# Will this change to a Trainium2 kernel pass its check?

The kernel runs 3 model parts in a row (ast, sdxl, stablelm) on the 8 cores of one Trainium2 chip. It is written with Tile and Bass and kept as a source tree under src/, which a build step joins into one file. The check builds it, runs it in the instruction-level simulator with the race detector on, and compares the outputs with a reference. The source before the change passes.

## The change

~~~diff
--- a/src/common/attend.py
+++ b/src/common/attend.py
@@ -6,10 +6,12 @@
     att = Attention(k, heads, p)
     k.stream.window(window, p.got["v"])
     def after_unit(u):
-        k.dve.wait(nc.gpsimd, k.dve.at)
+        k.act.wait(nc.gpsimd, k.act.at)
         ex.send("mix", mix_plan(heads, u, p.mixT, p.mix_in))
-    ready_qk = [p.got["k"], p.got["q"], (k.pool, p.ones), (k.act, k.act.at)]
-    ex.sent("mix").wait(nc.vector, ex.sent("mix").at)
+    for tally, mark in p.got["k"]:
+        tally.wait(nc.gpsimd, mark)
+    ready_qk = p.got["k"] + [p.got["q"], (k.pool, p.ones), (k.act, k.act.at)]
+    ex.sent("mix").wait(nc.scalar, ex.sent("mix").at)
     if filler:
         filler()
     k.warm(10, k.arena.banks[7])
@@ -37,12 +39,14 @@
                 self.score(*s)
                 self.k.warm(warm, self.a_bank)
             del steps[:n]
-        scores(8, warm=1)
+        scores(6, warm=1)
         self.row(0)
+        scores(2)
         lag = None
         for u in range(last + 1):
             for j in range(3):
                 self.probs(u, j)
+                scores(1 if (u, j) > (0, 0) else 3)
                 if lag is not None:
                     self.values(*lag)
                 lag = (u, j)
@@ -50,7 +54,7 @@
                     self.turn(u - 1)
                 if j == 1 and u < last:
                     self.row(u + 1)
-                scores(4 if (u, j) == (0, 0) else 2)
+                scores(1)
         self.values(*lag)
         self.turn(last)
     def score(self, u, tb, half):
@@ -143,10 +147,10 @@
         out, mixn = self.r_bank.ap.bitcast(BF16)[rows], self.mixn[u % 2]
         for tb in range(3):
             ins = nc.tensor.transpose(out[:, tb * P : (tb + 1) * P], mixn.ap[:, tb, :], k.ident[:])
-        k.pe.wait(nc.vector, k.pe.tick(ins))
+        k.pe.wait(nc.scalar, k.pe.tick(ins))
         mixn.give(k.pe)
         at = self.h.mix_col(slot) + (q0 - 2 * slot * UNIT)
-        k.dve.tick(nc.vector.tensor_copy(self.mixT[rows, at : at + UNIT], out[:, :UNIT]))
-        self.r_bank.give(k.dve)
+        k.act.tick(nc.scalar.copy(self.mixT[rows, at : at + UNIT], out[:, :UNIT]))
+        self.r_bank.give(k.act)
         self.after_unit(u)
 
--- a/src/common/consts.py
+++ b/src/common/consts.py
@@ -21,10 +21,11 @@
         self.total = total
         self.rows = k.arena.put(f"{name}_rows", [P, P], BF16, rows_at)
         self.cols = k.arena.put(f"{name}_cols", [P, total], F32, offset)
-    def load(self):
+    def load(self, queue, keys=None):
         for key, src in self.parts:
-            at, n = self.first[key], src.shape[-1] // P
-            self.k.side(self.name, self.rows[at : at + n, :], src.rearrange("(n p) -> n p", p=P), self.k.nc.scalar)
+            if keys is None or key in keys:
+                at, n = self.first[key], src.shape[-1] // P
+                self.k.side(self.name, self.rows[at : at + n, :], src.rearrange("(n p) -> n p", p=P), queue)
     def turn(self, bank):
         k, nc = self.k, self.k.nc
         k.loaded(self.name, nc.tensor)
--- a/src/common/qkv.py
+++ b/src/common/qkv.py
@@ -10,6 +10,10 @@
     for name, out, mine in (("k", p.kT, banks[0:2]), ("q", p.qT, banks[2:4])):
         channel_blocks(k, s, name, out, mine)
         plan = k_plan(s.heads, p.kT, p.K) if name == "k" else q_plan(s.heads, p.qT, p.Q)
+        if name == "k":
+            k.exchange.send(name, plan, ends=lambda d: f"k{d}")
+            p.got[name] = [k.exchange.got(f"k{d}", 1) for d in range(8)]
+            continue
         k.exchange.send(name, plan)
         p.got[name] = k.exchange.got(name, 8)
     for n, (entry, col, at, cols) in enumerate(s.pieces):
--- a/src/schedule.py
+++ b/src/schedule.py
@@ -24,12 +24,12 @@
     q = lm_plan.Plan(k, s)
     with section(k, "ast", also=(y0_all,)):
         k.stream.add(stream_order(k, a, s, q))
-        a.cols.load()
         k.stream.window(2)
-        k.loaded("ast_cols", nc.sync)
+        a.cols.load(nc.sync, ("g_a", "b_a", "b_k"))
+        a.cols.load(nc.scalar, ("b_q", "g_m", "b_m", "b_up"))
         k.stream.window(30)
-        s.cols.load()
-        q.cols.load()
+        s.cols.load(nc.scalar)
+        q.cols.load(nc.scalar)
         q.load_angles(k)
         q.load_table(k)
         k.start_warm()
~~~

## Review

The change moves the mix copy to the scalar engine, splits the K exchange into eight ends and loads the ast columns on two queues. The question here is how src/common/attend.py orders scores, row, probs, values and turn today.

~~~text
$ cat -n src/common/attend.py | sed -n '1,80p'
1	from src.common.dims import ACTF, ALU, AXIS, BF16, HEAD, P, SCALE, UNIT
2	from src.common.heads import mix_plan
3	V_COLS = HEAD + 2
4	def attend(k, p, heads, window, filler=None):
5	    ex, nc = k.exchange, k.nc
6	    att = Attention(k, heads, p)
7	    k.stream.window(window, p.got["v"])
8	    def after_unit(u):
9	        k.dve.wait(nc.gpsimd, k.dve.at)
10	        ex.send("mix", mix_plan(heads, u, p.mixT, p.mix_in))
11	    ready_qk = [p.got["k"], p.got["q"], (k.pool, p.ones), (k.act, k.act.at)]
12	    ex.sent("mix").wait(nc.vector, ex.sent("mix").at)
13	    if filler:
14	        filler()
15	    k.warm(10, k.arena.banks[7])
16	    att.run(ready_qk, [p.got["v"]], after_unit)
17	    p.got["mix"] = ex.got("mix", 8 * heads.slots)
18	    nc.scalar.preload_act_table(ACTF.Gelu_apprx_tanh)
19	    k.warm(8, k.arena.banks[5])
20	class Attention:
21	    def __init__(self, k, heads, p):
22	        self.k, self.h = k, heads
23	        self.Q, self.K, self.V, self.mixT, self.PT, self.mixn = p.Q, p.K, p.V, p.mixT, p.PT, p.mixn
24	        b = k.arena.banks
25	        self.s_banks, self.t_banks, self.a_bank, self.r_bank = b[0:2], [b[2:4], b[4:6]], b[6], b[7]
26	        self.nm2, self.nmb, self.recs = p.maxima
27	        self.row_marks, self.t_marks, self.norm_marks = {}, {}, {}
28	    def run(self, ready_qk, ready_v, after_unit):
29	        nc = self.k.nc
30	        self.ready_v, self.after_unit = ready_v, after_unit
31	        for tally, mark in ready_qk:
32	            tally.wait(nc.tensor, mark)
33	        last = len(self.h.units) - 1
34	        steps = [(u, tb, half) for u in range(last + 1) for tb in range(3) for half in range(2)]
35	        def scores(n, warm=0):
36	            for s in steps[:n]:
37	                self.score(*s)
38	                self.k.warm(warm, self.a_bank)
39	            del steps[:n]
40	        scores(8, warm=1)
41	        self.row(0)
42	        lag = None
43	        for u in range(last + 1):
44	            for j in range(3):
45	                self.probs(u, j)
46	                if lag is not None:
47	                    self.values(*lag)
48	                lag = (u, j)
49	                if j == 1 and u > 0:
50	                    self.turn(u - 1)
51	                if j == 1 and u < last:
52	                    self.row(u + 1)
53	                scores(4 if (u, j) == (0, 0) else 2)
54	        self.values(*lag)
55	        self.turn(last)
56	    def score(self, u, tb, half):
57	        k, nc = self.k, self.k.nc
58	        slot, q0, _ = self.h.units[u]
59	        bank = self.s_banks[half]
60	        bank.claim(nc.tensor)
61	        q = self.Q[:, q0 + tb * P : q0 + (tb + 1) * P]
62	        m = k.pe.tick(nc.tensor.matmul(bank.ap[:, :UNIT], lhsT=q, rhs=self.K[:, slot, half * UNIT : (half + 1) * UNIT], start=True, stop=True))
63	        k.pe.wait(nc.vector, m)
64	        k.dve.tick(nc.vector.tensor_reduce(self.nm2[:, u % 2, tb, half : half + 1], bank.ap[:, :UNIT], axis=AXIS.X, op=ALU.max, negate=True))
65	        bank.give(k.dve)
66	        if (tb, half) == (2, 1):
67	            k.dve.wait(nc.vector, k.dve.at)
68	            if u >= 2:
69	                k.pe.wait(nc.vector, self.row_marks[u - 2][0])
70	            nm = self.nm2[:, u % 2]
71	            k.dve.tick(nc.vector.tensor_tensor(self.nmb[:, u % 2, 0:3], nm[:, :, 0], nm[:, :, 1], op=ALU.min))
72	            self.row_marks[u] = [None, k.dve.at]
73	    def row(self, u):
74	        k, nc = self.k, self.k.nc
75	        _, q0, _ = self.h.units[u]
76	        k.dve.wait(nc.tensor, self.row_marks[u][1])
77	        self.r_bank.claim(nc.tensor)
78	        out = self.r_bank.ap[HEAD : HEAD + 1]
79	        for tb in range(3):
80	            ins = nc.tensor.matmul(out[:, tb * P : (tb + 1) * P], lhsT=self.nmb[:, u % 2, tb : tb + 1], rhs=k.ident[:], start=True, stop=True)
~~~

The lines show score, row and the run loop; row(0) waits on row_marks[0], and score 8 lies ahead of it in the old order. What do the rest of row, probs, values and turn claim, wait for and give?

~~~text
$ cat -n src/common/attend.py | sed -n '80,157p'
80	            ins = nc.tensor.matmul(out[:, tb * P : (tb + 1) * P], lhsT=self.nmb[:, u % 2, tb : tb + 1], rhs=k.ident[:], start=True, stop=True)
81	        m = self.row_marks[u][0] = k.pe.tick(ins)
82	        k.pe.wait(nc.scalar, m)
83	        self.row_marks[u][1] = k.act.tick(nc.scalar.copy(self.Q[HEAD : HEAD + 1, q0 : q0 + UNIT], out[:, :UNIT]))
84	        self.r_bank.give(k.act)
85	    def probs(self, u, j):
86	        k, nc = self.k, self.k.nc
87	        slot, q0, _ = self.h.units[u]
88	        if j == 0:
89	            k.act.wait(nc.tensor, self.row_marks[u][1])
90	        pair = self.t_banks[(3 * u + j) % 2]
91	        for i, bank in enumerate(pair):
92	            bank.claim(nc.tensor)
93	            keys = self.K[:, slot, (2 * j + i) * P : (2 * j + i + 1) * P]
94	            ins = nc.tensor.matmul(bank.ap[:, :UNIT], lhsT=keys, rhs=self.Q[:, q0 : q0 + UNIT], start=True, stop=True)
95	        k.pe.wait(nc.scalar, k.pe.tick(ins))
96	        first = 2 + 2 * ((3 * u + j) % 2)
97	        src = k.arena.psum[:, first : first + 2, :UNIT]
98	        pt = self.PT[u % 2]
99	        if j == 0:
100	            pt.claim(nc.scalar)
101	        self.t_marks[u, j] = k.act.tick(nc.scalar.activation(pt.ap[:, 2 * j : 2 * j + 2, :], src, ACTF.Exp, scale=SCALE))
102	        for bank in pair:
103	            bank.give(k.act)
104	    def values(self, u, j):
105	        k, nc = self.k, self.k.nc
106	        slot, _, _ = self.h.units[u]
107	        if (u, j) == (0, 0):
108	            for tally, mark in self.ready_v:
109	                tally.wait(nc.tensor, mark)
110	        if j == 0:
111	            self.a_bank.claim(nc.tensor)
112	        k.act.wait(nc.tensor, self.t_marks[u, j])
113	        pt, n = self.PT[u % 2], HEAD + 1
114	        for c in (2 * j, 2 * j + 1):
115	            v = self.V[:, c, V_COLS * slot : V_COLS * slot + n]
116	            for tb in range(3):
117	                ins = nc.tensor.matmul(
118	                    self.a_bank.ap[:, tb * n : (tb + 1) * n],
119	                    lhsT=pt.ap[:, c, tb * P : (tb + 1) * P],
120	                    rhs=v,
121	                    start=(c, tb) == (0, 0),
122	                    stop=c == 5,
123	                    skip_group_check=True,
124	                )
125	        if j < 2:
126	            return
127	        k.pe.wait(nc.vector, k.pe.tick(ins))
128	        pt.give(k.pe)
129	        sums = self.a_bank.ap[:, : 3 * n].rearrange("t (b n) -> t b n", b=3)
130	        rec = self.recs[:, u % 2, 0:3]
131	        k.dve.wait(nc.vector, k.dve.tick(nc.vector.reciprocal(rec, sums[:, :, HEAD])))
132	        mixn = self.mixn[u % 2]
133	        mixn.claim(nc.vector)
134	        k.dve.tick(nc.vector.tensor_tensor(mixn.ap, sums[:, :, :HEAD], rec.unsqueeze(2).to_broadcast([P, 3, HEAD]), op=ALU.mult))
135	        self.a_bank.give(k.dve)
136	        self.norm_marks[u] = k.dve.at
137	    def turn(self, u):
138	        k, nc = self.k, self.k.nc
139	        slot, q0, _ = self.h.units[u]
140	        rows = self.h.mix_rows(slot)
141	        k.dve.wait(nc.tensor, self.norm_marks[u])
142	        self.r_bank.claim(nc.tensor)
143	        out, mixn = self.r_bank.ap.bitcast(BF16)[rows], self.mixn[u % 2]
144	        for tb in range(3):
145	            ins = nc.tensor.transpose(out[:, tb * P : (tb + 1) * P], mixn.ap[:, tb, :], k.ident[:])
146	        k.pe.wait(nc.vector, k.pe.tick(ins))
147	        mixn.give(k.pe)
148	        at = self.h.mix_col(slot) + (q0 - 2 * slot * UNIT)
149	        k.dve.tick(nc.vector.tensor_copy(self.mixT[rows, at : at + UNIT], out[:, :UNIT]))
150	        self.r_bank.give(k.dve)
151	        self.after_unit(u)
~~~

The lines show row(u) waiting on row_marks[u][1], which score sets at (2, 1); the new counts 6, 2, 3 and 1 give 12 scores before (0, 1), where one more comes before row(1). Open hazards: mixT ordering, the eight k ends, the split column loads, score order. Where are the exchange ends and sends defined?

~~~text
$ grep -rnE 'ends|def send|def sent|def got|\.sent\(|\.got\(|exchange\.|ex\.send|Exchange' src
src/sdxl/self_attention.py:37:    ex.sent("y0").wait(nc.vector, ex.sent("y0").at)
src/sdxl/layer.py:20:    k.exchange.send("y1", lambda me, to: [(p.y1[:, :], y1_all[me * OWN : (me + 1) * OWN, :])] if to == 0 else [])
src/sdxl/layer.py:21:    k.exchange.got("y1", CORES)
src/sdxl/mlp.py:53:def send_slot(k, p, slot):
src/sdxl/mlp.py:56:    k.exchange.send("sums", lambda me, to: moves, distances=(slot,), ends=lambda d: "sums_far" if d > 3 else "sums_near")
src/sdxl/mlp.py:59:    far, near = ex.got("sums_far", 4), ex.got("sums_near", 3)
src/sdxl/memory.py:18:    nc, banks, sums = k.nc, k.arena.banks, k.exchange.sent("sums")
src/sdxl/memory.py:61:def send(k, p):
src/sdxl/memory.py:63:    k.exchange.send("memory", lambda me, to: key_moves(p, me) + value_moves(p, me))
src/sdxl/memory.py:64:    p.got["memory"] = k.exchange.got("memory", 8)
src/sdxl/cross_attention.py:110:    k.exchange.sent("mix").wait(nc.vector, k.exchange.sent("mix").at)
src/schedule.py:66:        k.exchange.drain()
src/common/section.py:19:    nc, arrived = k.nc, k.exchange.arrived(name)
src/common/core.py:3:from src.common.exchange import Exchange
src/common/core.py:18:        self.exchange = Exchange(self)
src/common/mlp.py:14:    sent = ex.sent(c.groups[-1][1])
src/common/mlp.py:25:    ex.send(c.groups[-1][1], to_slot, distances=list(names), ends=lambda d: names[d])
src/common/mlp.py:27:        p.got[name] = ex.got(name, sum(1 for s in slots if s))
src/common/exchange.py:6:class Exchange:
src/common/exchange.py:14:    def sent(self, name):
src/common/exchange.py:18:    def send(self, name, plan, distances=range(CORES), ends=None):
src/common/exchange.py:19:        ends = ends or (lambda d: name)
src/common/exchange.py:21:            self.arrived(ends(d))
src/common/exchange.py:32:                    end = dict(write_sem=self.arrived(ends(d)).sem, **place_of(arm, me ^ d))
src/common/exchange.py:40:                self.nc.gpsimd.remote_dma_fused(transfers, local_sem=self.sent(name).sem)
src/common/exchange.py:48:                    self.nc.gpsimd.sem_inc(self.sent(name).sem, max(counts))
src/common/exchange.py:49:        self.sent(name).expect(counts.pop())
src/common/exchange.py:52:        self.send(name, lambda me, to: [(src, slot(me))], distances=(0, 1, 2, 4, 6), ends=near)
src/common/exchange.py:53:        marks = [self.got(name, 2)]
src/common/exchange.py:55:            tally, mark = self.got(f"{name}{d}", 1)
src/common/exchange.py:59:        return marks + [self.got(f"{name}_on", 3)]
src/common/exchange.py:60:    def got(self, name, senders):
src/common/attend.py:10:        ex.send("mix", mix_plan(heads, u, p.mixT, p.mix_in))
src/common/attend.py:12:    ex.sent("mix").wait(nc.vector, ex.sent("mix").at)
src/common/attend.py:17:    p.got["mix"] = ex.got("mix", 8 * heads.slots)
src/common/qkv.py:13:        k.exchange.send(name, plan)
src/common/qkv.py:14:        p.got[name] = k.exchange.got(name, 8)
src/common/qkv.py:26:            k.exchange.sent("v").wait(eng, k.exchange.sent("v").at)
src/common/qkv.py:38:    k.exchange.send("v", v_plan(s.heads, p.v, p.V))
src/common/qkv.py:39:    p.got["v"] = k.exchange.got("v", 8)
(50 lines in all)
~~~

The list puts send, sent and got in src/common/exchange.py lines 14 to 60, and the K send in src/common/qkv.py line 13. What value does got return as its mark for eight separate ends?

~~~text
$ cat -n src/common/exchange.py | sed -n '1,80p'
1	from concourse import bass
2	from src.common.chip import ARMS, ENGINES, FAR, NEAR, place_of, rank_of
3	from src.common.dims import CORES
4	from src.common.tally import Tally
5	PORTS = 32
6	class Exchange:
7	    def __init__(self, k):
8	        self.k, self.nc = k, k.nc
9	        self.arrivals, self.departures = {}, {}
10	    def arrived(self, name):
11	        if name not in self.arrivals:
12	            self.arrivals[name] = Tally(self.k.tc, f"arrived_{name}")
13	        return self.arrivals[name]
14	    def sent(self, name):
15	        if name not in self.departures:
16	            self.departures[name] = Tally(self.k.tc, f"sent_{name}")
17	        return self.departures[name]
18	    def send(self, name, plan, distances=range(CORES), ends=None):
19	        ends = ends or (lambda d: name)
20	        for d in distances:
21	            self.arrived(ends(d))
22	        counts, idle = set(), []
23	        for arm in self.nc.gpsimd.switch_core_id(n=ARMS):
24	            me = rank_of(arm)
25	            transfers = []
26	            for mask, group in ((NEAR, range(0, 4)), (FAR, range(4, 8))):
27	                pieces = []
28	                for d in group:
29	                    if d not in distances:
30	                        continue
31	                    moves = plan(me, me ^ d)
32	                    end = dict(write_sem=self.arrived(ends(d)).sem, **place_of(arm, me ^ d))
33	                    moves = [m for src, dst in moves for m in cut(src, dst)]
34	                    if mask == FAR:
35	                        moves = moves[len(moves) // 2 :] + moves[: len(moves) // 2]
36	                    pieces += [([src], [bass.Dst(dst, **end)]) for src, dst in moves]
37	                if pieces:
38	                    transfers.append(bass.RemoteDMATransfer(dma_engine_mask=mask, pieces=pieces))
39	            if transfers:
40	                self.nc.gpsimd.remote_dma_fused(transfers, local_sem=self.sent(name).sem)
41	                counts.add(ENGINES * len(transfers))
42	            else:
43	                idle.append(rank_of(arm))
44	        assert len(counts) == 1, (name, counts)
45	        if idle:
46	            for arm in self.nc.gpsimd.switch_core_id(n=ARMS):
47	                if rank_of(arm) in idle:
48	                    self.nc.gpsimd.sem_inc(self.sent(name).sem, max(counts))
49	        self.sent(name).expect(counts.pop())
50	    def spread(self, name, src, slot):
51	        near = lambda d: name if d < 2 else f"{name}{d}"
52	        self.send(name, lambda me, to: [(src, slot(me))], distances=(0, 1, 2, 4, 6), ends=near)
53	        marks = [self.got(name, 2)]
54	        for d in (2, 4, 6):
55	            tally, mark = self.got(f"{name}{d}", 1)
56	            marks.append((tally, mark))
57	            tally.wait(self.nc.gpsimd, mark)
58	            self.send(f"{name}_on", lambda me, to, d=d: [(slot(me ^ d), slot(me ^ d))], distances=(1,))
59	        return marks + [self.got(f"{name}_on", 3)]
60	    def got(self, name, senders):
61	        return self.arrived(name), self.arrived(name).expect(ENGINES * senders)
62	    def drain(self, *names):
63	        for name, tally in self.departures.items():
64	            if not names or name in names:
65	                tally.wait(self.nc.gpsimd, tally.at)
66	def cut(src, dst):
67	    side = dst if "SB" in str(dst.space) else src
68	    first, n = side.start_partition(), side.shape[0]
69	    edges = [0] + [e for e in range(1, n) if (first + e) % PORTS == 0] + [n]
70	    return [(src[a:z], dst[a:z]) for a, z in zip(edges, edges[1:])]
~~~

The lines show got adds ENGINES times senders to an end's own tally. The column loads in src/schedule.py move to nc.sync in part, and load in src/common/consts.py takes a queue. How do load and turn in consts.py name the loads and wait for them?

~~~text
$ cat -n src/common/consts.py | sed -n '1,60p'
1	from src.common.dims import ACTF, ALU, BF16, F32, P
2	def identity(k):
3	    nc, ident = k.nc, k.ident
4	    m = k.pool.tick(nc.gpsimd.memset(ident[:], 1.0))
5	    k.pool.wait(nc.gpsimd, m)
6	    k.pool.tick(
7	        nc.gpsimd.affine_select(
8	            out=ident[:], in_=ident[:], pattern=[[1, P]], compare_op=ALU.is_equal, fill=0.0, base=0, channel_multiplier=-1
9	        )
10	    )
11	    k.ident_mark = k.pool.at
12	class Columns:
13	    def __init__(self, k, name, offset, parts, rows_at):
14	        self.k, self.name, self.parts, self.first = k, f"{name}_cols", parts, {}
15	        total, self.layer_cols = 0, {}
16	        for key, src in parts:
17	            self.first[key] = total
18	            self.layer_cols[key] = src.shape[-1] // P // 2
19	            total += src.shape[-1] // P
20	        assert total <= P
21	        self.total = total
22	        self.rows = k.arena.put(f"{name}_rows", [P, P], BF16, rows_at)
23	        self.cols = k.arena.put(f"{name}_cols", [P, total], F32, offset)
24	    def load(self):
25	        for key, src in self.parts:
26	            at, n = self.first[key], src.shape[-1] // P
27	            self.k.side(self.name, self.rows[at : at + n, :], src.rearrange("(n p) -> n p", p=P), self.k.nc.scalar)
28	    def turn(self, bank):
29	        k, nc = self.k, self.k.nc
30	        k.loaded(self.name, nc.tensor)
31	        k.pool.wait(nc.tensor, k.ident_mark)
32	        bank.claim(nc.tensor)
33	        out = bank.ap.bitcast(BF16)[:, : self.total]
34	        m = k.pe.tick(nc.tensor.transpose(out, self.rows[: self.total, :], k.ident[: self.total, : self.total]))
35	        k.pe.wait(nc.vector, m)
36	        m = k.dve.tick(nc.vector.tensor_copy(self.cols[:], out))
37	        bank.give(k.dve)
38	        for eng in (nc.vector, nc.scalar):
39	            k.dve.wait(eng, m)
40	    def get(self, key, start=0, n=1):
41	        key, layer = key if isinstance(key, tuple) else (key, 0)
42	        at = self.first[key] + layer * self.layer_cols[key] + start
43	        return self.cols[:, at : at + n]
44	def clear_qk(k, Q, K, V):
45	    nc = k.nc
46	    k.dve.tick(nc.vector.memset(Q[64:P], 0.0))
47	    k.dve.tick(nc.vector.memset(K[64:P], 0.0))
48	    k.dve.tick(nc.vector.memset(V[:, :, 64::66], 1.0))
49	    k.dve.wait(nc.scalar, k.dve.at)
50	    k.act.tick(nc.scalar.activation(K[64:65], K[64:65], ACTF.Copy, scale=0.0, bias=1.0))
51	def zero_row(k, Q):
52	    nc = k.nc
53	    k.pe.wait(nc.gpsimd, k.pe.at)
54	    k.pool.wait(nc.gpsimd, k.pool.at)
55	    return k.pool.tick(nc.gpsimd.memset(Q[64:65], 0.0))
~~~

The mix copy moves from the vector to the scalar engine, so any later wait on k.dve that covered mixT must be found. Which lines of src name mixT, mix_in, mixn or maxima, and where do they place them?

~~~text
$ grep -rnE 'mixT|mix_in|mixn|maxima|nm2|nmb|\brecs\b' src
src/sdxl/self_attention.py:38:    return project(k, p, "sdxl_o", p.mix_in, CHUNKS, PIECES, k.arena.banks[0:4], m)
src/sdxl/plan.py:33:        self.Q, self.K, self.V, self.PT, self.mixn, self.mix_in = ast.Q, ast.K, ast.V, ast.PT, ast.mixn, ast.mix_in
src/sdxl/plan.py:34:        self.maxima = ast.maxima
src/sdxl/plan.py:35:        self.mixT = a.shared("mixT", [P, 3 * UNIT], BF16, tag="sdxl_mixT")
src/sdxl/cross_attention.py:41:def maxima(k, p, g, mark):
src/sdxl/cross_attention.py:102:    k.act.tick(nc.scalar.copy(p.mix_in[:, first : first + count, :], src))
src/sdxl/cross_attention.py:113:    rows = [maxima(k, p, 0, marks[1])]
src/sdxl/cross_attention.py:116:    rows.append(maxima(k, p, 1, marks[3]))
src/sdxl/cross_attention.py:117:    rows.append(maxima(k, p, 2, marks[4]))
src/sdxl/cross_attention.py:129:    return project(k, p, "sdxl_co", p.mix_in, CHUNKS, PIECES, k.arena.banks[0:4], xb_mark)
src/common/arena.py:13:    mix_in=(25216, 1920),
src/common/arena.py:16:    nm2=(27392, 64),
src/common/arena.py:17:    nmb=(27456, 64),
src/common/arena.py:18:    recs=(27520, 64),
src/common/arena.py:40:    mixT=(27904, 2304),
src/common/arena.py:41:    mixn0=(30208, 384),
src/common/arena.py:42:    mixn1=(30592, 384),
src/common/arena.py:76:    lm_mixT=(44480, 1280),
src/common/attend.py:10:        ex.send("mix", mix_plan(heads, u, p.mixT, p.mix_in))
src/common/attend.py:23:        self.Q, self.K, self.V, self.mixT, self.PT, self.mixn = p.Q, p.K, p.V, p.mixT, p.PT, p.mixn
src/common/attend.py:26:        self.nm2, self.nmb, self.recs = p.maxima
src/common/attend.py:64:        k.dve.tick(nc.vector.tensor_reduce(self.nm2[:, u % 2, tb, half : half + 1], bank.ap[:, :UNIT], axis=AXIS.X, op=ALU.max, negate=True))
src/common/attend.py:70:            nm = self.nm2[:, u % 2]
src/common/attend.py:71:            k.dve.tick(nc.vector.tensor_tensor(self.nmb[:, u % 2, 0:3], nm[:, :, 0], nm[:, :, 1], op=ALU.min))
src/common/attend.py:80:            ins = nc.tensor.matmul(out[:, tb * P : (tb + 1) * P], lhsT=self.nmb[:, u % 2, tb : tb + 1], rhs=k.ident[:], start=True, stop=True)
src/common/attend.py:130:        rec = self.recs[:, u % 2, 0:3]
src/common/attend.py:132:        mixn = self.mixn[u % 2]
src/common/attend.py:133:        mixn.claim(nc.vector)
src/common/attend.py:134:        k.dve.tick(nc.vector.tensor_tensor(mixn.ap, sums[:, :, :HEAD], rec.unsqueeze(2).to_broadcast([P, 3, HEAD]), op=ALU.mult))
src/common/attend.py:143:        out, mixn = self.r_bank.ap.bitcast(BF16)[rows], self.mixn[u % 2]
src/common/attend.py:145:            ins = nc.tensor.transpose(out[:, tb * P : (tb + 1) * P], mixn.ap[:, tb, :], k.ident[:])
src/common/attend.py:147:        mixn.give(k.pe)
src/common/attend.py:149:        k.dve.tick(nc.vector.tensor_copy(self.mixT[rows, at : at + UNIT], out[:, :UNIT]))
src/common/heads.py:48:def mix_plan(h, unit, mixT, mix_in):
src/common/heads.py:55:        return [(mixT[h.mix_rows(slot), at : at + n], mix_in[rows_of(head), head // 2, first : first + n])]
src/ast/plan.py:34:        self.mixT = a.shared("mixT", [P, TOKENS], BF16, tag="ast_mixT")
src/ast/plan.py:35:        self.mix_in = a.kept("mix_in", [P, 10, OWN], BF16)
src/ast/plan.py:36:        self.maxima = (a.kept("nm2", [P, 2, 3, 2], F32), a.kept("nmb", [P, 2, 4], BF16), a.kept("recs", [P, 2, 4], F32))
src/ast/plan.py:37:        self.mixn = [Slot(a.shared(f"mixn{i}", [P, 3, HEAD], BF16)[:]) for i in range(2)]
src/ast/attention.py:29:    return project(k, p, f"ast{i}_o", p.mix_in, CHUNKS, PIECES, k.arena.banks[0:2], m)
(47 lines in all)
~~~

The list shows mixT as a shared tile; src/common/arena.py holds its placement. Which byte ranges do mixT, mixn and nm2 take, and who shares them?

~~~text
$ cat -n src/common/arena.py | sed -n '1,80p'
1	from src.common.dims import BANK, BF16, F32, P
2	from src.common.tally import Slot
3	RING = 91 * 1024
4	KEPT = RING
5	KEPT_PLAN = dict(
6	    ident=(0, 256),
7	    cols=(256, 1024),
8	    wide=(1280, 9216),
9	    x=(10496, 5120),
10	    xb=(15616, 5120),
11	    xn=(20736, 2560),
12	    hT=(23296, 1920),
13	    mix_in=(25216, 1920),
14	    stats=(27136, 192),
15	    small=(27328, 64),
16	    nm2=(27392, 64),
17	    nmb=(27456, 64),
18	    recs=(27520, 64),
19	    onehot=(27584, 1024),
20	    nmc=(28608, 64),
21	    nmcT=(28672, 1152),
22	    kvc=(29824, 832),
23	    lm_tables=(30656, 512),
24	    lm_cos=(31168, 672),
25	    lm_sin=(31840, 672),
26	    lm_masks=(32512, 512),
27	    idle=(33024, 1024),
28	)
29	KEPT_BYTES = 34048
30	SHARED = KEPT + KEPT_BYTES
31	SHARED_PLAN = dict(
32	    qT=(0, 1920),
33	    kT=(1920, 1920),
34	    v=(3840, 2560),
35	    Q=(6400, 3840),
36	    K=(10240, 4608),
37	    V=(14848, 3840),
38	    PT0=(18688, 4608),
39	    PT1=(23296, 4608),
40	    mixT=(27904, 2304),
41	    mixn0=(30208, 384),
42	    mixn1=(30592, 384),
43	    scratch=(30976, 2304),
44	    KTc=(33280, 2560),
45	    Vc=(35840, 3840),
46	    mem=(62208, 4096),
47	    memT=(51968, 4096),
48	    q2=(21760, 3840),
49	    PTc=(39680, 3840),
50	    mix_tok=(27904, 2560),
51	    hT_all=(6400, 15360),
52	    sdxl_part=(21760, 15360),
53	    ast_hT=(39680, 2304),
54	    ast_hid=(41984, 4608),
55	    ast_part=(46592, 1536),
56	    ast_sums=(48128, 1536),
57	    sums_in=(39680, 17920),
58	    hid=(57600, 7680),
59	    act0=(65280, 768),
60	    act1=(66048, 768),
61	    lm_hT=(0, 12288),
62	    lm_xres=(12288, 1536),
63	    lm_mix_all=(13824, 10240),
64	    lm_q=(24064, 1344),
65	    lm_k=(25408, 1344),
66	    lm_t0=(26752, 1344),
67	    lm_t1=(28096, 1344),
68	    lm_spun0=(29440, 1344),
69	    lm_spun1=(30784, 1344),
70	    lm_Q=(32128, 2688),
71	    lm_K=(34816, 2688),
72	    lm_PT0=(37504, 1920),
73	    lm_PT1=(39424, 1920),
74	    lm_V=(41344, 1600),
75	    lm_mix=(42944, 1536),
76	    lm_mixT=(44480, 1280),
77	    lm_vT=(45760, 1344),
78	    lm_x_odd=(47104, 2560),
79	    lm_y=(49664, 1536),
80	    lm_rows=(51200, 12288),
~~~

The part names given to the ast columns come from src/ast/plan.py, and the new load names seven keys over two queues. Do those seven keys cover the whole list?

~~~text
$ cat -n src/ast/plan.py | sed -n '1,75p'
1	from src.ast.config import CHUNKS, LAYERS, OWN_BLOCKS, WIDTH
2	from src.common.arena import KEPT, KEPT_PLAN, SHARED, SHARED_PLAN
3	from src.common.consts import Columns
4	from src.common.dims import BF16, F32, HEAD, OWN, P, TOKENS, UNIT
5	from src.common.stream import Entry, Side, rows
6	from src.common.tally import Slot
7	COLUMN_KEYS = ("g_a", "b_a", "b_q", "b_k", "g_m", "b_m", "b_up")
8	WIDE_KEYS = ("b_v", "b_o", "b_down")
9	def columns(k):
10	    parts = [(key, k.ins[f"ast_{key}"].rearrange("l n -> (l n)")) for key in COLUMN_KEYS]
11	    return Columns(k, "ast", KEPT + KEPT_PLAN["cols"][0], parts, SHARED + SHARED_PLAN["scratch"][0])
12	def weights(k):
13	    out = []
14	    for i in range(LAYERS):
15	        for key in ("k", "q", "v", "o"):
16	            w = k.ins[f"ast_w_{key}"][i]
17	            out.append(Entry(f"ast{i}_{key}", rows(w, 0, CHUNKS), CHUNKS, WIDTH))
18	        up, down = k.ins["ast_w_up"][i], k.ins["ast_w_down"][i]
19	        out += [Entry(f"ast{i}_up{j}", rows(up, 0, CHUNKS, WIDTH * j, WIDTH), CHUNKS, WIDTH) for j in range(2)]
20	        out += [Entry(f"ast{i}_down{j}", rows(down, CHUNKS * j, CHUNKS), CHUNKS, WIDTH) for j in range(2)]
21	    return out
22	class Plan:
23	    def __init__(self, k):
24	        a = k.arena
25	        self.x_in = a.put("x_in", [OWN, WIDTH], BF16, SHARED + SHARED_PLAN["PT1"][0])
26	        self.x = a.kept("x", [OWN, WIDTH], F32, tag="ast_x")
27	        self.xb = a.kept("xb", [OWN, WIDTH], F32, tag="ast_xb")
28	        self.y0 = a.put("ast_y0", [OWN, WIDTH], BF16, KEPT + KEPT_PLAN["x"][0] + 3072)
29	        self.wide = a.kept("wide", [OWN, 2 * len(WIDE_KEYS), WIDTH], BF16, tag="ast_wide")
30	        self.qT, self.kT, self.v = (a.shared(n, s, BF16, tag=f"ast_{n}") for n, s in (("qT", [P, 6, OWN]), ("kT", [P, 6, OWN]), ("v", [OWN, WIDTH])))
31	        self.Q = a.shared("Q", [P, 5 * UNIT], BF16)
32	        self.K = a.shared("K", [P, 3, TOKENS], BF16)
33	        self.V = a.shared("V", [P, 6, 3 * (HEAD + 2)], BF16)
34	        self.mixT = a.shared("mixT", [P, TOKENS], BF16, tag="ast_mixT")
35	        self.mix_in = a.kept("mix_in", [P, 10, OWN], BF16)
36	        self.maxima = (a.kept("nm2", [P, 2, 3, 2], F32), a.kept("nmb", [P, 2, 4], BF16), a.kept("recs", [P, 2, 4], F32))
37	        self.mixn = [Slot(a.shared(f"mixn{i}", [P, 3, HEAD], BF16)[:]) for i in range(2)]
38	        self.PT = [Slot(a.shared(f"PT{i}", [P, 6, UNIT], BF16)[:]) for i in range(2)]
39	        self.hT_all = a.shared("ast_hT", [P, 2, CHUNKS, OWN], BF16)
40	        self.hid = a.shared("ast_hid", [P, OWN_BLOCKS, 2 * OWN], BF16)
41	        self.acts = None
42	        self.part = a.shared("ast_part", [OWN, WIDTH], BF16)
43	        self.sums_in = a.shared("ast_sums", [OWN, WIDTH], BF16)
44	        self.got = {}
45	        self.cols = columns(k)
46	    def wide_of(self, key, layer):
47	        return self.wide[:, WIDE_KEYS.index(key) * 2 + layer, :]
48	    def load_wide(self, k, i, keys=WIDE_KEYS):
49	        for key in keys:
50	            k.side(f"{key}{i}", self.wide_of(key, i), k.ins[f"ast_{key}"][i, :].partition_broadcast(OWN))
51	    def items(self, k):
52	        first = [Side("x", lambda: k.side("x", self.x_in[:], k.ins["ast_x"][:, :]), 1536)]
53	        w = weights(k)
54	        wide = [Side(f"ast_wide{i}{key}", lambda i=i, key=key: self.load_wide(k, i, (key,)), 1536) for i in range(LAYERS) for key in WIDE_KEYS]
55	        return first + w[0:3] + wide[0:1] + w[3:4] + wide[1:3] + w[4:10] + wide[3:4] + w[10:12] + wide[4:6] + w[12:]
~~~

Unit order and the plans for K, Q and mix lie in src/common/heads.py; mix_plan stands at line 48. Does every distance move some K bytes to its end?

~~~text
$ cat -n src/common/heads.py | sed -n '1,75p'
1	from src.common.dims import CORES, HALF, HEAD, OWN, P, TOKENS, UNIT
2	class Heads:
3	    def __init__(self, full):
4	        self.full, self.slots = full, full + 1
5	        self.units = [(f, 2 * f * UNIT + h * UNIT, range(4 * h, 4 * h + 4)) for f in range(full) for h in (0, 1)]
6	        self.units.append((full, 2 * full * UNIT, range(CORES)))
7	    def head(self, rank, slot):
8	        return CORES * slot + rank if slot < self.full else CORES * slot + rank // 2
9	    def queries(self, rank, slot):
10	        return (0, OWN) if slot < self.full else (rank % 2 * HALF, HALF)
11	    def mix_col(self, slot):
12	        return TOKENS if slot == 2 else 0
13	    def mix_rows(self, slot):
14	        return slice(HEAD, P) if slot == 1 else slice(0, HEAD)
15	def rows_of(head):
16	    return slice(head % 2 * HEAD, head % 2 * HEAD + HEAD)
17	def token_runs(rank, first=0, count=OWN, at=None):
18	    start = OWN * rank + first if at is None else at
19	    out, done = [], 0
20	    while done < count:
21	        chunk, p = divmod(start + done, P)
22	        n = min(count - done, P - p)
23	        out.append((first + done, n, chunk, p))
24	        done += n
25	    return out
26	def k_plan(h, kT, K):
27	    return lambda me, to: [
28	        (kT[rows_of(h.head(to, s)), h.head(to, s) // 2, :], K[0:HEAD, s, OWN * me : OWN * (me + 1)]) for s in range(h.slots)
29	    ]
30	def q_plan(h, qT, Q):
31	    def plan(me, to):
32	        out = []
33	        for s in range(h.slots):
34	            head, (first, n) = h.head(to, s), h.queries(to, s)
35	            col = 2 * s * UNIT + n * me
36	            out.append((qT[rows_of(head), head // 2, first : first + n], Q[0:HEAD, col : col + n]))
37	        return out
38	    return plan
39	def v_plan(h, v, V):
40	    def plan(me, to):
41	        out = []
42	        for s in range(h.slots):
43	            head, col = h.head(to, s), (HEAD + 2) * s
44	            for row, n, chunk, p in token_runs(me):
45	                out.append((v[row : row + n, head * HEAD : (head + 1) * HEAD], V[p : p + n, chunk, col : col + HEAD]))
46	        return out
47	    return plan
48	def mix_plan(h, unit, mixT, mix_in):
49	    slot, _, ranks = h.units[unit]
50	    def plan(me, to):
51	        if to not in ranks:
52	            return []
53	        head, (first, n) = h.head(me, slot), h.queries(me, slot)
54	        at = h.mix_col(slot) + n * to
55	        return [(mixT[h.mix_rows(slot), at : at + n], mix_in[rows_of(head), head // 2, first : first + n])]
56	    return plan
~~~

The lines show seven column keys fully covered, k ends with one sender each, and mix_tok (27904, 2560) over mixT and mixn0. Open: gpsimd lost its wait on k.dve. Which src lines issue or wait on gpsimd work?

~~~text
$ grep -rnE 'gpsimd|mix_tok|sdxl_part|banks\[6:8\]|banks\[7\]' src
src/sdxl/self_attention.py:19:        k.arena.banks[6:8],
src/sdxl/layer.py:19:    k.dve.wait(k.nc.gpsimd, p.x_mark)
src/sdxl/mlp.py:50:                    tally.wait(nc.gpsimd, tally.at)
src/sdxl/plan.py:47:        self.mix_tok = a.shared("mix_tok", [OWN, 2 * CHUNKS, HEAD], BF16)
src/sdxl/plan.py:52:        self.part = a.shared("sdxl_part", [P, 6, WIDTH], BF16)
src/sdxl/memory.py:6:        k.pool.wait(nc.gpsimd, k.pool.at)
src/sdxl/memory.py:8:    pool(lambda: nc.gpsimd.memset(p.Vc[:, :, HEAD], 1.0))
src/sdxl/memory.py:9:    pool(lambda: nc.gpsimd.memset(p.nmcT[:], 0.0))
src/sdxl/memory.py:10:    pool(lambda: nc.gpsimd.tensor_copy(p.onehot[:], k.ident[:, 0:4].unsqueeze(2).to_broadcast([P, 4, P])))
src/sdxl/memory.py:13:    k.pe.wait(nc.gpsimd, k.pe.at)
src/sdxl/memory.py:15:        k.pool.wait(nc.gpsimd, k.pool.at)
src/sdxl/memory.py:16:        k.pool.tick(nc.gpsimd.memset(p.q2[rows, :, side, :], 0.0))
src/sdxl/memory.py:62:    k.act.wait(k.nc.gpsimd, p.v_own_mark)
src/sdxl/cross_attention.py:13:    for tally, mark in layer_norm(k, p.x, sources, EPS, CHUNKS, g, b, k.arena.banks[6:8], on_act=3, filler=warm):
src/sdxl/cross_attention.py:42:    nc, bank = k.nc, k.arena.banks[7]
src/sdxl/cross_attention.py:88:        k.dve.tick(nc.vector.tensor_tensor(p.mix_tok[:, heads, :], src[:, :, :HEAD], wide, op=ALU.mult))
src/sdxl/cross_attention.py:98:        src = p.mix_tok[:, 2 * (first + j) : 2 * (first + j) + 2, :].rearrange("t h e -> t (h e)")
src/common/norm.py:12:        k.pool.tick(k.nc.gpsimd.memset(self.small[:, 7:8], -0.5))
src/common/norm.py:26:    k.dve.wait(nc.gpsimd, k.dve.tick(V.tensor_scalar(rs, var, eps, None, ALU.add)))
src/common/norm.py:27:    k.pool.wait(nc.gpsimd, k.pool.at)
src/common/norm.py:28:    k.pool.wait(V, k.pool.tick(nc.gpsimd.tensor_tensor(rs, rs, b.small[:, 7:8], op=ALU.pow)))
src/common/section.py:11:        pool = k.nc.gpsimd
src/common/section.py:21:    for arm in nc.gpsimd.switch_core_id(n=ARMS):
src/common/section.py:23:            nc.gpsimd.wait_ge(arrived.sem, arrived.at)
src/common/section.py:24:    nc.gpsimd.sem_inc(fin.sem, 1)
src/common/arena.py:50:    mix_tok=(27904, 2560),
src/common/arena.py:52:    sdxl_part=(21760, 15360),
src/common/mlp.py:17:    p.h_ready = layer_norm(k, p.x, sources, c.eps, c.chunks, c.gain, c.shift, k.arena.banks[6:8], c.on_act, out=out, filler=filler)
src/common/mlp.py:19:        tally.wait(nc.gpsimd, mark)
src/common/consts.py:4:    m = k.pool.tick(nc.gpsimd.memset(ident[:], 1.0))
src/common/consts.py:5:    k.pool.wait(nc.gpsimd, m)
src/common/consts.py:7:        nc.gpsimd.affine_select(
src/common/consts.py:53:    k.pe.wait(nc.gpsimd, k.pe.at)
src/common/consts.py:54:    k.pool.wait(nc.gpsimd, k.pool.at)
src/common/consts.py:55:    return k.pool.tick(nc.gpsimd.memset(Q[64:65], 0.0))
src/common/exchange.py:23:        for arm in self.nc.gpsimd.switch_core_id(n=ARMS):
src/common/exchange.py:40:                self.nc.gpsimd.remote_dma_fused(transfers, local_sem=self.sent(name).sem)
src/common/exchange.py:46:            for arm in self.nc.gpsimd.switch_core_id(n=ARMS):
src/common/exchange.py:48:                    self.nc.gpsimd.sem_inc(self.sent(name).sem, max(counts))
src/common/exchange.py:57:            tally.wait(self.nc.gpsimd, mark)
(69 lines in all)
~~~

Line 110 of src/sdxl/cross_attention.py makes vector wait for the mix sends, and mix_tok shares bytes with mixT and mixn0. Which engine writes mix_tok there, and is every such write behind that wait now that the copies run on scalar?

~~~text
$ cat -n src/sdxl/cross_attention.py | sed -n '55,130p'
55	    nc = k.nc
56	    first, count = GROUPS[g]
57	    k.act.wait(nc.tensor, mark)
58	    marks = []
59	    for half in range(count // 2):
60	        bank = k.arena.banks[2 + half]
61	        bank.claim(nc.tensor)
62	        for j in range(2):
63	            pair = first + 2 * half + j
64	            out = bank.ap[:, j * 2 * OWN : (j + 1) * 2 * OWN]
65	            nc.tensor.matmul(out, lhsT=p.KTc[:, pair, :], rhs=p.q2[:, pair].rearrange("p s n -> p (s n)"), start=True, stop=False)
66	            ins = nc.tensor.matmul(out, lhsT=p.onehot[:, pair - first, :], rhs=p.nmcT[:, g, :], start=False, stop=True)
67	        k.pe.wait(nc.scalar, k.pe.tick(ins))
68	        dst = p.PTc[:, 2 * first + 4 * half : 2 * first + 4 * half + 4, :].rearrange("p h n -> p (h n)")
69	        marks.append(k.act.tick(nc.scalar.activation(dst, bank.ap[:, : 4 * OWN], ACTF.Exp, scale=SCALE)))
70	        bank.give(k.act)
71	    return marks
72	def values(k, p, g, marks):
73	    nc = k.nc
74	    first, count = GROUPS[g]
75	    for half in range(count // 2):
76	        bank = k.arena.banks[4 + half]
77	        k.act.wait(nc.tensor, marks[half])
78	        bank.claim(nc.tensor)
79	        heads = slice(2 * first + 4 * half, 2 * first + 4 * half + 4)
80	        for j in range(4):
81	            h = heads.start + j
82	            ins = nc.tensor.matmul(bank.ap[:OWN, j * V_COLS : (j + 1) * V_COLS], lhsT=p.PTc[:, h, :], rhs=p.Vc[:, h, :V_COLS], start=True, stop=True)
83	        k.pe.wait(nc.vector, k.pe.tick(ins))
84	        src = bank.ap[:OWN, : 4 * V_COLS].rearrange("t (j e) -> t j e", j=4)
85	        rec = p.rec[:, heads]
86	        k.dve.wait(nc.vector, k.dve.tick(nc.vector.reciprocal(rec, src[:, :, HEAD])))
87	        wide = rec.unsqueeze(2).to_broadcast([OWN, 4, HEAD])
88	        k.dve.tick(nc.vector.tensor_tensor(p.mix_tok[:, heads, :], src[:, :, :HEAD], wide, op=ALU.mult))
89	        bank.give(k.dve)
90	    return k.dve.at
91	def turn(k, p, g, mark):
92	    nc, bank = k.nc, k.arena.banks[6]
93	    first, count = GROUPS[g]
94	    k.dve.wait(nc.tensor, mark)
95	    bank.claim(nc.tensor)
96	    out = bank.ap.bitcast(BF16)
97	    for j in range(count):
98	        src = p.mix_tok[:, 2 * (first + j) : 2 * (first + j) + 2, :].rearrange("t h e -> t (h e)")
99	        ins = nc.tensor.transpose(out[:, j * OWN : (j + 1) * OWN], src, k.ident[:OWN, :OWN])
100	    k.pe.wait(nc.scalar, k.pe.tick(ins))
101	    src = out[:, : count * OWN].rearrange("e (j t) -> e j t", j=count)
102	    k.act.tick(nc.scalar.copy(p.mix_in[:, first : first + count, :], src))
103	    bank.give(k.act)
104	def cross(k, p, pieces):
105	    nc = k.nc
106	    k.pool.wait(nc.tensor, k.pool.at)
107	    queries(k, p, pieces)
108	    tally, mark = p.got["memory"]
109	    tally.wait(nc.tensor, mark)
110	    k.exchange.sent("mix").wait(nc.vector, k.exchange.sent("mix").at)
111	    k.pe.wait(nc.scalar, k.pe.at)
112	    marks = [scores(k, p, n) for n in range(4)]
113	    rows = [maxima(k, p, 0, marks[1])]
114	    marks.append(scores(k, p, 4))
115	    done = [probs(k, p, 0, rows[0])]
116	    rows.append(maxima(k, p, 1, marks[3]))
117	    rows.append(maxima(k, p, 2, marks[4]))
118	    done.append(probs(k, p, 1, rows[1]))
119	    m = values(k, p, 0, done[0])
120	    done.append(probs(k, p, 2, rows[2]))
121	    turn(k, p, 0, m)
122	    m = values(k, p, 1, done[1])
123	    turn(k, p, 1, m)
124	    m = values(k, p, 2, done[2])
125	    k.loaded("sdxl_b_co", nc.vector)
126	    xb_mark = k.dve.tick(nc.vector.tensor_tensor(p.xb[:], p.x[:], p.wide_of("b_co"), op=ALU.add))
127	    turn(k, p, 2, m)
128	    k.act.wait(nc.tensor, k.act.at)
129	    return project(k, p, "sdxl_co", p.mix_in, CHUNKS, PIECES, k.arena.banks[0:4], xb_mark)
~~~

mix_tok is written by vector at line 88 after the wait of line 110. The r_bank credit passes from k.dve to k.act, and layer_norm receives banks[6:8] from src/common/mlp.py line 17. Does src/common/norm.py claim those banks before it writes them?

~~~text
$ cat -n src/common/norm.py | sed -n '1,80p'
1	from src.common.dims import ACTF, ALU, BF16, F32, OWN, P
2	class NormBuffers:
3	    def __init__(self, k):
4	        a = k.arena
5	        self.stats = a.kept("stats", [OWN, 8, 6], F32)
6	        self.small = a.kept("small", [OWN, 8], F32)
7	        self.xn = a.kept("xn", [OWN, 1280], BF16)
8	        self.hT = a.kept("hT", [P, 10, OWN], BF16)
9	        self.xn_free = []
10	        self.hT_free = []
11	    def start(self, k):
12	        k.pool.tick(k.nc.gpsimd.memset(self.small[:, 7:8], -0.5))
13	def statistics(k, pieces, eps, again=0):
14	    nc, b = k.nc, k.norm
15	    V = nc.vector
16	    for i, (src, tally, mark) in enumerate(pieces):
17	        tally.wait(V, mark)
18	        k.dve.tick(V.bn_stats(b.stats[:, i, :], src))
19	    k.dve.wait(V, k.dve.at)
20	    n = len(pieces)
21	    if again:
22	        k.dve.wait(V, k.dve.tick(V.tensor_copy(b.stats[:, n : n + again, :], b.stats[:, :again, :])))
23	    mean, var, rs = b.small[:, 0:1], b.small[:, 1:2], b.small[:, 2:3]
24	    m = k.dve.tick(V.bn_aggr(b.small[:, 0:2], b.stats[:, : n + again, :].rearrange("p a b -> p (a b)")))
25	    k.dve.wait(V, m)
26	    k.dve.wait(nc.gpsimd, k.dve.tick(V.tensor_scalar(rs, var, eps, None, ALU.add)))
27	    k.pool.wait(nc.gpsimd, k.pool.at)
28	    k.pool.wait(V, k.pool.tick(nc.gpsimd.tensor_tensor(rs, rs, b.small[:, 7:8], op=ALU.pow)))
29	    return mean, rs
30	def layer_norm(k, x, pieces, eps, blocks, gain, shift, banks, on_act, targets=None, out=None, cols=None, again=0, filler=None):
31	    nc, b = k.nc, k.norm
32	    out = b.hT if out is None else out
33	    cols = cols or slice(0, OWN)
34	    targets = targets or (lambda block: [block])
35	    mean, rs = statistics(k, pieces, eps, again)
36	    for tally, mark in b.xn_free:
37	        tally.wait(nc.vector, mark)
38	    half = (blocks + 1) // 2
39	    marks = []
40	    for a, z in ((0, half), (half, blocks)):
41	        part = slice(a * P, z * P)
42	        marks.append(k.dve.tick(nc.vector.tensor_scalar(b.xn[:, part], x[:, part], mean, rs, ALU.subtract, ALU.mult)))
43	    if filler:
44	        filler()
45	    split = blocks - on_act
46	    groups = [(0, split, banks[0], nc.vector, k.dve), (split, blocks, banks[1], nc.scalar, k.act)]
47	    turned = []
48	    for a, z, bank, _, _ in groups:
49	        bank.claim(nc.tensor)
50	        for c in range(a, z):
51	            k.dve.wait(nc.tensor, marks[0 if c < half else 1])
52	            dst = bank.ap.bitcast(BF16)[:, (c - a) * OWN : (c - a + 1) * OWN]
53	            t = nc.tensor.transpose(dst, b.xn[:, c * P : (c + 1) * P], k.ident[:OWN, :OWN])
54	        turned.append(k.pe.tick(t))
55	    b.xn_free = [(k.pe, k.pe.at)]
56	    for (a, z, bank, eng, tally), mark in zip(groups, turned):
57	        k.pe.wait(eng, mark)
58	        for t2, m2 in b.hT_free:
59	            t2.wait(eng, m2)
60	        for c in range(a, z):
61	            src = bank.ap.bitcast(BF16)[:, (c - a) * OWN : (c - a + 1) * OWN][:, cols]
62	            for to in targets(c):
63	                if eng is nc.vector:
64	                    k.dve.tick(nc.vector.tensor_scalar(out[:, to, :], src, gain(to), shift(to), ALU.mult, ALU.add))
65	                else:
66	                    k.act.tick(nc.scalar.activation(out[:, to, :], src, ACTF.Identity, bias=shift(to), scale=gain(to)))
67	        bank.give(tally)
68	    return [(k.dve, k.dve.at), (k.act, k.act.at)]
~~~

Norm claims both banks at line 49. Open: one tally raised from sync and scalar, and the semaphore total. Does the check on the changed kernel pass?

## Verdict

1. Changed: mix copies move to scalar, K gets eight ends, ast columns use two queues, scores are reordered.
2. mixT: attend.py 12 kept the old sends ahead of vector's copies. Scalar now takes that wait, and gpsimd waits for k.act before each mix send. mix_tok (27904, 2560) overlaps mixT, but its vector write (cross_attention.py 88) follows the wait of line 110.
3. Bank 7: turn gives it to k.act; row, turn and norm.py 49 claim it.
4. Scores: 6+2+3+1 = 12 precede (0, 1), so row_marks[1] exists at row(1); later row(u+1) calls follow 6(u+2) scores. Vector's nm2 order stays; the wait of attend.py 67 and the row_marks[u-2] wait still guard nm2 and nmb.
5. K ends: exchange.py 61 expects ENGINES per sender, and each end has one. Tensor and gpsimd wait on all eight before mix goes out; the last unit goes to all ranks (heads.py 6), so a next-layer K send likely follows those waits. The gpsimd wait follows this core's own K send, so no cycle was found.
6. Columns: seven keys match ast/plan.py 7; tensor waits for the loads (consts.py 30). One tally raised from two queues: open, weighed low, as is the semaphore limit.
7. The heaviest risk is the mixT handover, and it closes.

Forecast: passes.

## The check

~~~text
tile_stack_ast_sdxl_stablelm.py: 37 modules, 2014 lines
Relative error of output 0 in the simulator: 3.789e-03
Relative error of output 1 in the simulator: 4.638e-03
Relative error of output 2 in the simulator: 4.653e-03
1 passed
~~~

## What the pass rests on

The changed kernel passes, with relative errors of 3.789e-03, 4.638e-03 and 4.653e-03. The mixT handover weighed most in the review. With the new wait of gpsimd on k.act in after_unit taken away, does the check stop, and with which message?

The wait k.act.wait(nc.gpsimd, k.act.at) in after_unit holds each mix send until the scalar engine has copied the turned unit into mixT. It replaces the wait on k.dve, since the copy moved. Without it the waits for gpsimd left in attend.py are those on the K ends, and none of them covers the copy, so mixT can be sent before the first copy. The remote DMA should then read bytes of ast_mixT that nothing has written, in the first layer.

~~~diff
--- a/src/common/attend.py
+++ b/src/common/attend.py
@@ -6,7 +6,6 @@
     att = Attention(k, heads, p)
     k.stream.window(window, p.got["v"])
     def after_unit(u):
-        k.act.wait(nc.gpsimd, k.act.at)
         ex.send("mix", mix_plan(heads, u, p.mixT, p.mix_in))
     for tally, mark in p.got["k"]:
         tally.wait(nc.gpsimd, mark)
~~~

The build likely succeeds and the run likely stops in the first ast layer at the mix send of src/common/attend.py, with an uninitialized read of mixT by the DMA, unless the race detector reports a RaceCondition on mixT first.

~~~text
tile_stack_ast_sdxl_stablelm.py: 37 modules, 2013 lines
E   concourse.bass_interp.WorkerFailure: Worker process crashed during simulation: 6 (exit code 1)
E   Worker 6 raised RuntimeError: Attempt to read data for sbuf tensor timed_kernel/ast_mixT_112 (id: 25) accessed memory that's uninitialized [len(self.mem_ids) = 100]
E   caused by RuntimeError: in instruction I-1500: OpDebugInfo(OpDebugInfoData { op_name: None, tensorizer_id: None, filename: Some("tile_stack_ast_sdxl_stablelm.py"), lineno: Some(268), bass_funcname: Some("common_exchange__Exchange.send"), kernel_name: Some("test_tile_stack_ast_sdxl_stablelm:timed_kernel"), 
1 failed
~~~

## Why

In src/common/attend.py the change moves the copy into mixT from the vector to the scalar engine, and in after_unit gpsimd waits on k.act instead of k.dve before it sends mix. The changed kernel passed. With that one wait removed, worker 6, which is core 5, stopped in Exchange.send on an uninitialized read of ast_mixT; this message comes from the check on what a read finds, not from the race detector. The runs do not isolate the scalar wait on earlier mix sends, the eight K ends, the two column queues or the new placing of the scores. In the two versions that passed, gpsimd waited before each mix send of attend.py on the tally of the engine that had copied into mixT, and the version without that wait failed.

Read before the verdict: src/common/attend.py:1-80, src/common/attend.py:80-157, src/common/exchange.py:1-80, src/common/consts.py:1-60, src/common/arena.py:1-80, src/ast/plan.py:1-75, src/common/heads.py:1-75, src/sdxl/cross_attention.py:55-130, src/common/norm.py:1-80.
